# Will this change to a Trainium2 kernel pass its check?

The kernel runs 3 model parts in a row (llama1b, internvit, internlm) on the 8 cores of one Trainium2 chip. It is written with Tile and Bass and kept as a source tree under src/, which a build step joins into one file. The check builds it, runs it in the instruction-level simulator with the race detector on, and compares the outputs with a reference. The source before the change passes.

## The change

~~~diff
--- a/src/common/collect.py
+++ b/src/common/collect.py
@@ -18,17 +18,14 @@
                 arrivals = sum(route(base, r)[0].bit_count() * len(pieces(r)) for r in range(CORES))
                 handle.wait_inc(handle.sems[0], arrivals, acquire=[whole])
 class Collector:
-    def __init__(self, k, name, out):
-        self.k, self.out, self.tiles = k, out, out.shape[0] // 128
-        self.parts = {}
-        self.name = name
-    def send(self, cols, parts):
-        whole = self.k.nc.dram_tensor(f"{self.name}_{cols.start}", [self.out.shape[0], cols.stop - cols.start], BF16)
-        view = whole[:, :].rearrange("(j r i) f -> r j i f", j=self.tiles, r=CORES)
-        to_first(self.k, whole[:, :], lambda rank: [(view[rank, j : j + n], t[row : row + n * RUN, :]) for t, row, j, n in parts])
-        self.parts[cols.start] = whole, cols
-        return whole
-    def store(self, start):
-        nc, (whole, cols) = self.k.nc, self.parts[start]
-        nc.sync.dma_start(out=self.out[:, cols], in_=whole[:, :], cond=nc.sync.partition_id() == 0)
+    def __init__(self, k, name, out, width):
+        self.k, self.out, self.tiles, self.width = k, out, out.shape[0] // 128, width
+        self.whole = [k.nc.dram_tensor(f"{name}_{b}", [out.shape[0], width], BF16) for b in range(out.shape[1] // width)]
+    def send(self, block, parts):
+        whole = self.whole[block][:, :]
+        view = whole.rearrange("(j r i) f -> r j i f", j=self.tiles, r=CORES)
+        to_first(self.k, whole, lambda rank: [(view[rank, j : j + n], t[row : row + n * RUN, :]) for t, row, j, n in parts])
+    def store(self, block):
+        nc, cols = self.k.nc, slice(block * self.width, (block + 1) * self.width)
+        nc.sync.dma_start(out=self.out[:, cols], in_=self.whole[block][:, :], cond=nc.sync.partition_id() == 0)
 
--- a/src/internlm/plan.py
+++ b/src/internlm/plan.py
@@ -1,7 +1,7 @@
 from src.internlm.config import D, HID, KD, KH
 PLAN = [
     ("m.w_gate0", 8 * HID, 2, "l.up1b", "m.up"), ("m.w_up0", 8 * HID, 2, "l.up1b", "m.up"), ("m.w_gate1", 8 * HID, 2, "l.down1", "m.up"),
-    ("m.w_up1", 8 * HID, 2, "l.down1", "m.up"), ("m.w_down", 2 * D * 2, 4, "v.attn", "m.down"),
+    ("m.w_up1", 8 * HID, 2, "l.down1", "m.up"), ("m.w_down", 2 * D * 2, 4, "v.down", "m.down"),
     ("m.h", 2048, 1, "v.up", "v.down"), ("m.junk", 2048, 1, "v.up", "v.down"), ("m.own", 8 * 32, 1, "v.up", "v.down"),
     ("m.all", 8 * 256, 1, "v.up", "v.down"), ("m.hT", KD * 192, 1, "v.down", "m.up"),
     ("m.g", HID * 4, 1, "m.up", "m.up"), ("m.hid", HID * 2, 1, "m.up", "m.up"), ("m.hidT", KH * 192, 1, "m.up", "m.down"),
--- a/src/llama1b/qkv.py
+++ b/src/llama1b/qkv.py
@@ -49,7 +49,7 @@
     yield from [None] * 2
     yield from rope.scaled(k, s, 1)
 def turning(k, s, c, dst, ps, scale, swaps):
-    flat = rope.flat(k, ps[:], scale)
+    flat = rope.flat(k, ps[:], scale, k.nc.scalar if c else k.nc.vector)
     yield
     swapped = swaps.get([P, HALF])
     rope.swap(k, s, flat, swapped[:])
--- a/src/llama1b/rope.py
+++ b/src/llama1b/rope.py
@@ -37,9 +37,12 @@
         s.tables[c].append(arena.get("l.trigR", [P, HALF], F32))
         nc.vector.tensor_tensor(out=s.tables[c][-1][:], in0=flat[:, c * HALF : (c + 1) * HALF], in1=ps[:], op=ALU.mult)
     yield
-def flat(k, src, scale):
+def flat(k, src, scale, engine):
     out = k.arena.get("l.qb", [P, HALF], BF16)
-    k.nc.scalar.mul(out[:], src, scale)
+    if engine is k.nc.scalar:
+        engine.mul(out[:], src, scale)
+    else:
+        engine.tensor_scalar(out=out[:], in0=src, scalar1=scale, scalar2=None, op0=ALU.mult)
     return out
 def swap(k, s, src, ps):
     k.nc.tensor.matmul(ps, lhsT=s.perm[:], rhs=src[:], start=True, stop=True)
--- a/src/schedule.py
+++ b/src/schedule.py
@@ -52,15 +52,16 @@
     k.consts.vectors(k, 3)
     attend.start(k, s)
     with opened(k, [attend.dst(s, 0)]) as x:
-        weave(attend.run(k, s, 0), qkv.run(k, s, 1, 5), 5)
+        rest = qkv.run(k, s, 1, 5)
+        weave_steps(attend.run(k, s, 0), rest, 4, 18)
         attend.send(x, s, 0)
     enter("l.attn1")
     attention = attend.run(k, s, 1)
     with opened(k, oproj.landing(k, s, 0), 4) as x:
-        advance(attention, 5)
-        o = oproj.run(k, s, 0, x, 6)
-        advance(o, 33)
-        weave(attention, o, 1, 0, 5)
+        drain(rest)
+        advance(attention, 3)
+        drain(oproj.run(k, s, 0, x, 6))
+    advance(attention, 3)
     return attention
 def llama_mlp(k, s, v, m, attention):
     enter = k.arena.enter
@@ -93,6 +94,8 @@
     with opened(k, v_norm.landing(k, v, 0), 2) as x:
         down.total(k, s, 0, 0, Banks(k.arena, "total", 6, 2))
         weave(ups, v_norm.run(k, v, 0, s.y[0], "internvit_g_a", "internvit_b_a", 6, x), 0.1)
+    s.out = collect.Collector(k, "y0", k.outs[0], WIDE)
+    s.out.send(0, [(s.y[0], place(0, 0) * 64, 0, 3)])
     enter("l.up1b")
     m_weights.up(k, m, 0)
     up.section(k, s, 1, range(4, 8), Banks(k.arena, "gu", 0, 6), 3)
@@ -112,8 +115,6 @@
     for half in range(2):
         with opened(k, down.landing(k, s, half, 1), 2) as x:
             down.send(x, s, half, 1)
-    s.out = collect.Collector(k, "y0", k.outs[0])
-    s.out.send(slice(0, WIDE), [(s.y[0], place(h, 0) * 64, 3 * h, 3) for h in range(2)])
     drain(v_qkv.run(k, v, 0, banks))
     k.warm.run(7, 6)
     enter("v.qkv")
@@ -123,7 +124,6 @@
     enter, x0 = k.arena.enter, s.y[0]
     enter("v.attn")
     v_weights.rows(k, v, "v.rows_m", ("b_down", "ls_m"))
-    m_weights.down(k, m)
     v_attend.start(k, v)
     v_oproj.start(k, v)
     attention = v_attend.run(k, v)
@@ -158,23 +158,25 @@
         v_down.total(k, v, [1], sums)
         weave(ups, m_norm.rows(k, m, v.y[:32, :], 6, x), 0.2)
     enter("v.down")
-    s.out.send(slice(WIDE, 2 * WIDE), [(s.y[1], place(h, 1) * 64, 3 * h, 3) for h in range(2)])
-    for start in (0, WIDE):
-        s.out.store(start)
+    m_weights.down(k, m)
+    s.out.send(0, [(s.y[0], place(1, 0) * 64, 3, 3)])
+    s.out.send(1, [(s.y[1], place(h, 1) * 64, 3 * h, 3) for h in range(2)])
+    for block in range(2):
+        s.out.store(block)
     with opened(k, [v.recv[:, 1:5, :]]) as x:
         v_down.section(k, v, [2, 3, 4, 5], banks)
         v_down.send(x, v, [2, 3, 4, 5])
     m_norm.gain(k, m)
 def finish(k, v, m):
-    y1, sums, cols = collect.Collector(k, "y1", k.outs[1]), Banks(k.arena, "sum", 4, 2), slice(0, 1024)
+    y1, sums = collect.Collector(k, "y1", k.outs[1], 1024), Banks(k.arena, "sum", 4, 2)
     k.arena.enter("m.up")
     ups = m_up.run(k, m)
     advance(ups, 32)
     v_down.total(k, v, [2], sums)
     v_down.total(k, v, [3, 4, 5], sums)
-    whole = y1.send(cols, [(v.y, 16, 0, 2), (v.y, 64, 2, 3)])
+    y1.send(0, [(v.y, 16, 0, 2), (v.y, 64, 2, 3)])
     y1.store(0)
-    m_down.residual(k, m, whole)
+    m_down.residual(k, m, y1.whole[0])
     drain(ups)
     k.arena.enter("m.down")
     m_down.run(k, m)
~~~

## Review

The change moves a collect send earlier, moves the m.w_down load later, reorders attention and output projection, and puts a scaling on the vector engine. This look asks how to_first counts arrivals and which engine and semaphores it uses in src/common/collect.py.

~~~text
$ cat -n src/common/collect.py | sed -n '1,40p'
1	from concourse import mybir
2	from concourse.replica_groups import get_dma_mask_from_physical, logical_to_physical_core_id
3	from src.common.base import BF16, CORES, GROUP
4	from src.common.owners import RUN
5	def route(base, rank):
6	    first = logical_to_physical_core_id(base)
7	    return get_dma_mask_from_physical(logical_to_physical_core_id(base + rank), first), first
8	def to_first(k, whole, pieces):
9	    tc = k.tc
10	    with tc.collective(replica_groups=GROUP, shared_outs=[whole], sems=1, stream="out", alternate_barrier_sems=True) as handle:
11	        for arm in tc.SwitchCoreId([mybir.EngineType.Pool], n=128):
12	            rank = arm.logical % CORES
13	            base = arm.logical - rank
14	            mask, first = route(base, rank)
15	            for dst, src in pieces(rank):
16	                handle.remote_dma(dst, src, remote_sem=handle.sems[0], pid=first % CORES, routing_id=arm.pa.rid, dma_engine_mask=mask)
17	            if rank == 0:
18	                arrivals = sum(route(base, r)[0].bit_count() * len(pieces(r)) for r in range(CORES))
19	                handle.wait_inc(handle.sems[0], arrivals, acquire=[whole])
20	class Collector:
21	    def __init__(self, k, name, out):
22	        self.k, self.out, self.tiles = k, out, out.shape[0] // 128
23	        self.parts = {}
24	        self.name = name
25	    def send(self, cols, parts):
26	        whole = self.k.nc.dram_tensor(f"{self.name}_{cols.start}", [self.out.shape[0], cols.stop - cols.start], BF16)
27	        view = whole[:, :].rearrange("(j r i) f -> r j i f", j=self.tiles, r=CORES)
28	        to_first(self.k, whole[:, :], lambda rank: [(view[rank, j : j + n], t[row : row + n * RUN, :]) for t, row, j, n in parts])
29	        self.parts[cols.start] = whole, cols
30	        return whole
31	    def store(self, start):
32	        nc, (whole, cols) = self.k.nc, self.parts[start]
33	        nc.sync.dma_start(out=self.out[:, cols], in_=whole[:, :], cond=nc.sync.partition_id() == 0)
~~~

This look asks in what order the source before the change runs the phases in src/schedule.py, up to l.up0b.

~~~text
$ cat -n src/schedule.py | sed -n '1,80p'
1	from contextlib import ExitStack
2	from types import SimpleNamespace
3	from concourse import mybir
4	from src.common import collect, consts
5	from src.common.arena import Arena, Banks
6	from src.common.base import BF16, P
7	from src.common.exchange import opened
8	from src.common.pipeline import Pipelines
9	from src.common.stream import Stream
10	from src.common.warm import Warmer
11	from src.common.order import advance, drain, weave, weave_steps
12	from src.internlm import down as m_down
13	from src.internlm import norm as m_norm
14	from src.internlm import plan as m_plan
15	from src.internlm import up as m_up
16	from src.internlm import weights as m_weights
17	from src.internvit import attend as v_attend
18	from src.internvit import down as v_down
19	from src.internvit import norm as v_norm
20	from src.internvit import oproj as v_oproj
21	from src.internvit import plan as v_plan
22	from src.internvit import qkv as v_qkv
23	from src.internvit import up as v_up
24	from src.internvit import weights as v_weights
25	from src.internvit.config import KH, N
26	from src.llama1b import attend, down, load, oproj, plan, qkv, rope, up, weights
27	from src.llama1b.config import WIDE, place
28	ORDER = "load l.qkv l.attn0 l.attn1 l.up0 l.up0b l.down0 l.up1 l.up1b l.down1 v.qkv v.attn v.oproj v.up v.down m.up m.down end".split()
29	IN_ORDER = {mybir.EngineType.PE, mybir.EngineType.Activation, mybir.EngineType.DVE, mybir.EngineType.Pool, mybir.EngineType.SP}
30	def llama_attention(k, s):
31	    enter, s.hA, s.hid, s.x1, s.recv, s.send = k.arena.enter, [], [], [], {}, {}
32	    k.warm = Warmer(k)
33	    load.fetch(k, s)
34	    weights.qkv(k, s)
35	    load.fetch_rest(k, s)
36	    s.w_gate, s.w_up = [], []
37	    weights.o(k, s)
38	    rope.fetch(k, s)
39	    k.warm.run(7, 10)
40	    k.consts = consts.Consts(k)
41	    k.consts.fetch_vectors(k)
42	    load.start(k, s)
43	    load.factors(k, s, 0)
44	    drain(load.run(k, s, 0, Banks(k.arena, "flip", 0, 5)))
45	    load.factors(k, s, 1)
46	    enter("l.qkv")
47	    qkv.start(k, s)
48	    weave(qkv.run(k, s, 0, 0), load.run(k, s, 1, Banks(k.arena, "flip", 3, 2)), 0.25, 24)
49	    enter("l.attn0")
50	    weights.up(k, s, 0)
51	    oproj.residual(k, s)
52	    k.consts.vectors(k, 3)
53	    attend.start(k, s)
54	    with opened(k, [attend.dst(s, 0)]) as x:
55	        weave(attend.run(k, s, 0), qkv.run(k, s, 1, 5), 5)
56	        attend.send(x, s, 0)
57	    enter("l.attn1")
58	    attention = attend.run(k, s, 1)
59	    with opened(k, oproj.landing(k, s, 0), 4) as x:
60	        advance(attention, 5)
61	        o = oproj.run(k, s, 0, x, 6)
62	        advance(o, 33)
63	        weave(attention, o, 1, 0, 5)
64	    return attention
65	def llama_mlp(k, s, v, m, attention):
66	    enter = k.arena.enter
67	    enter("l.up0")
68	    up.start(k, s, 0)
69	    ups = up.run(k, s, 0, range(8), Banks(k.arena, "gu", 4, 4), 2)
70	    with opened(k, [attend.dst(s, 1)]) as x:
71	        weave_steps(ups, attention, 0.1, 52)
72	        k.stream.after = s.last_up
73	        weights.up(k, s, 1)
74	        k.stream.after = None
75	        weave(ups, attention, 0.1, 0, 40)
76	        attend.send(x, s, 1)
77	    enter("l.up0b")
78	    with opened(k, oproj.landing(k, s, 1), 4) as x:
79	        advance(ups, 64)
80	        weave(ups, oproj.run(k, s, 1, x, 0), 0.6, 0, 70)
~~~

Schedule lines 1 to 80 show the order up to l.up0b; collect.py shows a Pool switch with a cross-core count on sems[0] of stream "out". This look asks how the next phases open exchanges around the moved sends and the moved m.w_down load.

~~~text
$ cat -n src/schedule.py | sed -n '80,159p'
80	        weave(ups, oproj.run(k, s, 1, x, 0), 0.6, 0, 70)
81	    enter("l.down0")
82	    weights.down(k, s)
83	    with opened(k, down.landing(k, s, 0, 0), 2) as x:
84	        drain(ups)
85	        down.section(k, s, 0, 0, Banks(k.arena, "y", 0, 4))
86	        down.send(x, s, 0, 0)
87	    enter("l.up1")
88	    v_weights.attention(k, v)
89	    s.y = [k.arena.get("l.y0", [P, WIDE], BF16)]
90	    up.start(k, s, 1)
91	    ups = up.run(k, s, 1, range(4), Banks(k.arena, "gu", 0, 4), 2)
92	    advance(ups, 64)
93	    with opened(k, v_norm.landing(k, v, 0), 2) as x:
94	        down.total(k, s, 0, 0, Banks(k.arena, "total", 6, 2))
95	        weave(ups, v_norm.run(k, v, 0, s.y[0], "internvit_g_a", "internvit_b_a", 6, x), 0.1)
96	    enter("l.up1b")
97	    m_weights.up(k, m, 0)
98	    up.section(k, s, 1, range(4, 8), Banks(k.arena, "gu", 0, 6), 3)
99	    enter("l.down1")
100	    v_weights.mlp(k, v)
101	    m_weights.up(k, m, 1)
102	    v_qkv.start(k, v)
103	    banks = Banks(k.arena, "y", 0, 4)
104	    with opened(k, down.landing(k, s, 1, 0), 2) as x:
105	        down.section(k, s, 1, 0, banks)
106	        down.send(x, s, 1, 0)
107	    down.section(k, s, 0, 1, banks)
108	    down.total(k, s, 1, 0, Banks(k.arena, "total", 4, 2))
109	    with opened(k, v_norm.landing(k, v, 1), 2) as x:
110	        weave(down.share(k, s, 1, 1, banks), v_norm.run(k, v, 1, s.y[0], "internvit_g_a", "internvit_b_a", 6, x), 0.15)
111	    banks = Banks(k.arena, "vqkv", 0, 4)
112	    for half in range(2):
113	        with opened(k, down.landing(k, s, half, 1), 2) as x:
114	            down.send(x, s, half, 1)
115	    s.out = collect.Collector(k, "y0", k.outs[0])
116	    s.out.send(slice(0, WIDE), [(s.y[0], place(h, 0) * 64, 3 * h, 3) for h in range(2)])
117	    drain(v_qkv.run(k, v, 0, banks))
118	    k.warm.run(7, 6)
119	    enter("v.qkv")
120	    v_weights.rows(k, v, "v.rows_a", ("b_o", "ls_a"))
121	    drain(v_qkv.run(k, v, 1, banks))
122	def internvit_attention(k, s, v, m):
123	    enter, x0 = k.arena.enter, s.y[0]
124	    enter("v.attn")
125	    v_weights.rows(k, v, "v.rows_m", ("b_down", "ls_m"))
126	    m_weights.down(k, m)
127	    v_attend.start(k, v)
128	    v_oproj.start(k, v)
129	    attention = v_attend.run(k, v)
130	    with opened(k, [v.mixA[0][:]]) as x:
131	        advance(attention, 10)
132	        v_attend.send(x, v, 0)
133	    with opened(k, [v.mixA[1][:]]) as x:
134	        drain(attention)
135	        v_attend.send(x, v, 1)
136	    enter("v.oproj")
137	    s.y.append(k.arena.get("l.y1", [P, WIDE], BF16))
138	    for half in range(2):
139	        down.total(k, s, half, 1, Banks(k.arena, "total", 2, 2))
140	    with opened(k, v_norm.landing(k, v, 0), 2) as x:
141	        drain(v_oproj.run(k, v, 0, x0, 7))
142	        weave(v_oproj.run(k, v, 1, x0, 6), v_norm.run(k, v, 0, v.x1, "internvit_g_m", "internvit_b_m", 0, x), 0.25)
143	    k.warm.run(1, 6)
144	def internvit_mlp(k, s, v, m):
145	    enter = k.arena.enter
146	    enter("v.up")
147	    v.hid = k.arena.get("v.hid", [P, KH, N], BF16)
148	    v_down.start(k, v)
149	    banks, sums = Banks(k.arena, "up", 0, 4), Banks(k.arena, "sum", 4, 2)
150	    with opened(k, v_norm.landing(k, v, 1), 2) as x:
151	        weave(v_up.run(k, v, 0, banks), v_norm.run(k, v, 1, v.x1, "internvit_g_m", "internvit_b_m", 6, x), 0.2)
152	    with opened(k, [v.recv[:, 0:1, :]]) as x:
153	        drain(v_down.share(k, v, [1], banks))
154	        v_down.send(x, v, [1])
155	    k.warm.run(7, 6)
156	    ups = v_up.run(k, v, 1, banks)
157	    with opened(k, m_norm.landing(k, m)) as x:
158	        v_down.total(k, v, [1], sums)
159	        weave(ups, m_norm.rows(k, m, v.y[:32, :], 6, x), 0.2)
~~~

This look asks how finish and the kernel's main function close src/schedule.py, and which Tile settings they choose.

~~~text
$ cat -n src/schedule.py | sed -n '160,235p'
160	    enter("v.down")
161	    s.out.send(slice(WIDE, 2 * WIDE), [(s.y[1], place(h, 1) * 64, 3 * h, 3) for h in range(2)])
162	    for start in (0, WIDE):
163	        s.out.store(start)
164	    with opened(k, [v.recv[:, 1:5, :]]) as x:
165	        v_down.section(k, v, [2, 3, 4, 5], banks)
166	        v_down.send(x, v, [2, 3, 4, 5])
167	    m_norm.gain(k, m)
168	def finish(k, v, m):
169	    y1, sums, cols = collect.Collector(k, "y1", k.outs[1]), Banks(k.arena, "sum", 4, 2), slice(0, 1024)
170	    k.arena.enter("m.up")
171	    ups = m_up.run(k, m)
172	    advance(ups, 32)
173	    v_down.total(k, v, [2], sums)
174	    v_down.total(k, v, [3, 4, 5], sums)
175	    whole = y1.send(cols, [(v.y, 16, 0, 2), (v.y, 64, 2, 3)])
176	    y1.store(0)
177	    m_down.residual(k, m, whole)
178	    drain(ups)
179	    k.arena.enter("m.down")
180	    m_down.run(k, m)
181	def run(tc, ins, outs):
182	    with ExitStack() as stack:
183	        k = SimpleNamespace(tc=tc, nc=tc.nc, ins=ins, outs=outs, exchanges=0, stream=Stream(tc), pipelines=Pipelines(tc))
184	        k.arena = Arena(tc, stack, consts.PLAN + plan.PLAN + v_plan.PLAN + m_plan.PLAN, ORDER)
185	        stack.enter_context(tc.manual_schedule(engines=IN_ORDER))
186	        s, v, m = SimpleNamespace(), SimpleNamespace(hA={}), SimpleNamespace(w_gate=[], w_up=[])
187	        llama_mlp(k, s, v, m, llama_attention(k, s))
188	        internvit_attention(k, s, v, m)
189	        internvit_mlp(k, s, v, m)
190	        finish(k, v, m)
~~~

This look asks what advance, drain, weave and weave_steps do with their numbers, which decides the new order of attention steps.

~~~text
$ cat -n src/common/order.py | sed -n '1,70p'
1	from concourse import mybir
2	def behind(tc, later, earlier):
3	    info = mybir.DependencyInfo(mybir.DependencyClass.Sync, mybir.DependencyReason.DATA)
4	    bare = lambda x: x if isinstance(x, mybir.Instruction) else x.ins
5	    tc.add_manual_dep(bare(later), bare(earlier).name, info, reason="order by hand")
6	def drain(*stages):
7	    for stage in stages:
8	        for _ in stage:
9	            pass
10	def advance(stage, steps):
11	    for _ in range(steps):
12	        next(stage, None)
13	def weave_steps(main, side, rate, steps):
14	    due = 0.0
15	    for _ in range(steps):
16	        next(main, None)
17	        due += rate
18	        while due >= 1:
19	            due -= 1
20	            next(side, None)
21	def weave(main, side, rate, skip=0, steps=10**6):
22	    due = 0.0
23	    for n in range(steps):
24	        if next(main, main) is main:
25	            break
26	        due += rate if n >= skip else 0
27	        while due >= 1:
28	            due -= 1
29	            next(side, None)
30	    drain(side)
~~~

Phase names such as l.up1b bound the life of each planned tile. This look asks how src/common/arena.py places tiles, what enter does, and how Banks hands out PSUM banks.

~~~text
$ cat -n src/common/arena.py | sed -n '1,80p'
1	from random import Random
2	from src.common.base import F32, size_of
3	LIMIT = 207 * 1024
4	ALIGN = 64
5	BANK = 2048
6	def up(n):
7	    return -(-n // ALIGN) * ALIGN
8	def fit(rows, at):
9	    placed, where, out = [], {}, []
10	    for row in rows:
11	        name, size, copies, first, last = row
12	        total, a, b = up(size) * copies, at[first], at[last]
13	        offset = 0
14	        for lo, hi in sorted((o, o + n) for o, n, c, d in placed if not (d < a or b < c)):
15	            if offset + total <= lo:
16	                break
17	            offset = max(offset, hi)
18	        placed.append((offset, total, a, b))
19	        where[name] = (offset, up(size), copies)
20	        if offset + total > LIMIT:
21	            out.append(row)
22	    return where, out
23	def pack(rows, order):
24	    at, dice = {stage: i for i, stage in enumerate(order)}, Random(1)
25	    rows = sorted(rows, key=lambda r: -up(r[1]) * r[2])
26	    for _ in range(3000):
27	        where, out = fit(rows, at)
28	        if not out:
29	            return where
30	        row = dice.choice(out)
31	        n = rows.index(row)
32	        rows.insert(dice.randrange(max(n, 1)), rows.pop(n))
33	    live = {s: sum(up(r[1]) * r[2] for r in rows if at[r[3]] <= at[s] <= at[r[4]]) for s in order}
34	    raise AssertionError(f"the buffers do not fit; bytes live in each stage: {live}")
35	class Arena:
36	    def __init__(self, tc, stack, rows, order):
37	        self.where, self.order, self.now = pack(rows, order), order, 0
38	        self.life = {name: (order.index(first), order.index(last)) for name, _, _, first, last in rows}
39	        self.sbuf = stack.enter_context(tc.sbuf_pool(name="arena", bufs=1))
40	        self.psum = stack.enter_context(tc.psum_pool(name="banks", bufs=1))
41	        self.turn = {}
42	    def enter(self, stage):
43	        self.now = self.order.index(stage)
44	    def get(self, name, shape, dtype):
45	        first, last = self.life[name]
46	        assert first <= self.now <= last, f"{name} in stage {self.order[self.now]}"
47	        offset, size, copies = self.where[name]
48	        n = self.turn[name] = self.turn.get(name, -1) + 1
49	        free = size_of(dtype)
50	        for d in shape[1:]:
51	            free *= d
52	        assert free <= size, f"{name}: {free} > {size} bytes"
53	        return self.sbuf.tile(list(shape), dtype, offset=offset + n % copies * size, name=name.replace(".", "_"))
54	    def bank(self, first, shape, dtype=F32, name="bank"):
55	        return self.psum.tile(list(shape), dtype, offset=first * BANK, name=name)
56	class Banks:
57	    def __init__(self, arena, name, first, count, width=1):
58	        self.arena, self.name, self.width = arena, name, width
59	        self.starts, self.n = list(range(first, first + count, width)), 0
60	    def get(self, shape, dtype=F32):
61	        start = self.starts[self.n % len(self.starts)]
62	        self.n += 1
63	        return self.arena.bank(start, shape, dtype, self.name)
~~~

The attention generator is advanced by new counts of steps. This look asks on which banks src/llama1b/attend.py runs the attention.

~~~text
$ cat -n src/llama1b/attend.py | sed -n '1,80p'
1	from src.common import owners
2	from src.common.attention import Attention
3	from src.common.base import BF16, CORES, P
4	from src.llama1b.config import HALF, HEADS, TILES
5	def start(k, s):
6	    nc, arena = k.nc, k.arena
7	    s.mixT = [arena.get("l.mixT", [P, CORES, 2, owners.OWN], BF16) for _ in range(2)]
8	    s.mixO = [arena.get("l.mixO", [P, 2 * HALF + owners.RUN], BF16) for _ in range(2)]
9	    for mix in s.mixO:
10	        nc.gpsimd.memset(mix[:, 2 * HALF :], 0.0)
11	def run(k, s, half):
12	    nc = k.nc
13	    def put(i, ps):
14	        j = i % 3 * owners.RUN
15	        for a in range(2):
16	            nc.scalar.copy(s.mixT[half][:, :, a, j : j + owners.RUN], ps[:, a, :].rearrange("p (r i) -> p r i", i=owners.RUN))
17	    banks = ((0, 1), (2, 3), (4,)) if half == 0 else ((0, 4), (2,), (3,))
18	    q = lambda h, i: s.q[half][:, h // 2, i % 3 * P : (i % 3 + 1) * P]
19	    return Attention(k, "l", HEADS, TILES, q, lambda h, a, b: s.k[:, h % 2, a:b], lambda h, j: s.v[:, j, :], put, True, lambda i: banks, 8 if half else 10**6).run(range(3 * half, 3 * half + 3))
20	def dst(s, half):
21	    return s.mixO[half][:, : 2 * HALF].rearrange("p (r m) -> p r m", r=CORES)
22	def send(x, s, half):
23	    x.scatter((dst(s, half), s.mixT[half][:].rearrange("p s a m -> p s (a m)"), "R p S m -> S p R m"))
~~~

The step count of the attention generator decides whether 18 steps exhaust half 0 before attend.send. This look asks how many yields src/common/attention.py makes, and in which order it writes the mix and takes banks.

~~~text
$ cat -n src/common/attention.py | sed -n '1,80p'
1	from src.common.base import ACT, ALU, BF16, F32, P, X, blocks
2	from src.common.flip import flip
3	class Attention:
4	    def __init__(self, k, prefix, heads, tiles, q, key, v, put, causal, banks, single=10**6):
5	        self.kit, self.prefix, self.heads, self.tiles, self.q, self.k, self.v, self.put, self.causal, self.banks = k, prefix, heads, tiles, q, key, v, put, causal, banks
6	        self.single = single
7	    def bank(self, item, which, shape, dtype=F32):
8	        of = self.banks(item["i"])[which] if which else self.banks(item["i"])[0][: 1 if item["n"] >= self.single else None]
9	        return self.kit.arena.bank(of[item["n"] % len(of)], shape, dtype, ("s", "pT", "av")[which])
10	    def keys(self, i):
11	        return (i + 1) * P if self.causal else self.tiles * P
12	    def score(self, item):
13	        kit, i, h = self.kit, item["i"], item["h"]
14	        nc, mm, c, q, keys = kit.nc, kit.nc.tensor.matmul, kit.consts, self.q(h, i), self.keys(i)
15	        s, full = self.bank(item, 0, [P, -(-keys // 512) * 512]), keys - P if self.causal else keys
16	        for a, n in blocks(full, 512):
17	            mm(s[:, a : a + n], lhsT=q, rhs=self.k(h, a, a + n), start=True, stop=True)
18	        if self.causal:
19	            mm(s[:, full:keys], lhsT=q, rhs=self.k(h, full, keys), start=True, stop=False)
20	            mm(s[:, full:keys], lhsT=c.ident[:], rhs=c.mask[:], start=False, stop=True)
21	        top, total = item["stat"][:, 0, h : h + 1], item["stat"][:, 1, h : h + 1]
22	        nc.vector.tensor_reduce(out=top, in_=s[:, :keys], op=ALU.max, axis=X, negate=True)
23	        item["p"] = kit.arena.get(self.prefix + ".p", [P, keys], BF16)
24	        nc.scalar.activation(out=item["p"][:], in_=s[:, :keys], func=ACT.Exp, bias=top, accum_out=total)
25	    def turn(self, item):
26	        kit, keys = self.kit, self.keys(item["i"])
27	        ps = self.bank(item, 1, [P, keys], BF16)
28	        for a, _ in blocks(keys, P):
29	            flip(kit, ps[:, a : a + P], item["p"][:, a : a + P])
30	        item["pT"] = kit.arena.get(self.prefix + ".pT", [P, keys], BF16)
31	        (kit.nc.scalar.copy if item["n"] % 5 in (1, 4) else kit.nc.vector.tensor_copy)(item["pT"][:], ps[:])
32	    def product(self, item):
33	        h, n = item["h"], self.keys(item["i"]) // P
34	        for j in range(n):
35	            self.kit.nc.tensor.matmul(item["av"][:, h * 64 : h * 64 + 64], lhsT=item["pT"][:, j * P : (j + 1) * P], rhs=self.v(h, j), start=j == 0, stop=j == n - 1)
36	    def divide(self, item):
37	        kit, n, stat = self.kit, self.heads, item["stat"]
38	        kit.nc.vector.reciprocal(stat[:, 1, :n], stat[:, 1, :n])
39	        item["mix"] = kit.arena.get(self.prefix + ".mix", [P, n, 64], BF16)
40	        av = item["av"][:].rearrange("p (h e) -> p h e", h=n)
41	        kit.nc.vector.tensor_tensor(out=item["mix"][:], in0=av, in1=stat[:, 1, :n].unsqueeze(2).to_broadcast([P, n, 64]), op=ALU.mult)
42	    def finish(self, item, then):
43	        ps = self.bank(dict(i=then, n=item["n"]), 1, [P, self.heads // 2, P], BF16)
44	        for a in range(self.heads // 2):
45	            flip(self.kit, ps[:, a, :], item["mix"][:, 2 * a : 2 * a + 2, :].rearrange("p h e -> p (h e)"))
46	        self.put(item["i"], ps)
47	    def run(self, tiles):
48	        todo, items = [(i, h) for i in tiles for h in range(self.heads)], []
49	        last = lambda n: 0 <= n < len(todo) and todo[n][1] == self.heads - 1
50	        for n in range(len(todo) + 6):
51	            if last(n - 5):
52	                self.finish(items[n - 5], todo[min(n, len(todo) - 1)][0])
53	            if n < len(todo):
54	                i, h = todo[n]
55	                if h == 0:
56	                    shared = dict(stat=self.kit.arena.get(self.prefix + ".stat", [P, 2, 4], F32), av=self.bank(dict(i=i, n=i), 2, [P, self.heads * 64]))
57	                items.append(dict(i=i, h=h, n=n, **shared))
58	                self.score(items[n])
59	            yield
60	            if 2 <= n < len(todo) + 2:
61	                self.turn(items[n - 2])
62	            if 3 <= n < len(todo) + 3:
63	                self.product(items[n - 3])
64	            if last(n - 3):
65	                self.divide(items[n - 3])
~~~

Attention has 18 yields and finishes half 0 within 18 steps. In half 1 only 6 steps now precede up.run, so items 6 and 7 come during it, and item 7 takes bank 4. This look asks when src/llama1b/up.py holds bank 4.

~~~text
$ cat -n src/llama1b/up.py | sed -n '1,60p'
1	from src.common import owners, pipeline
2	from src.common.base import ACT, ALU, BF16, F32, P
3	from src.llama1b.config import HALF, KH, PARTS
4	def start(k, s, half):
5	    s.hid.append(k.arena.get(f"l.hid{half}", [P, KH, HALF], BF16))
6	def chain(s, half, w, m, parts):
7	    w = w[m // 4]
8	    return [(w[f][:, m % 4 * P : (m % 4 + 1) * P], s.hA[half][p][:, :, f % 4, :]) for p in parts for f in range(PARTS[p].start, PARTS[p].stop)]
9	def run(k, s, half, ms, banks, together):
10	    for first in range(ms[0], ms[-1] + 1, together):
11	        todo = [(m, [banks.get([P, HALF]) for _ in range(2)]) for m in range(first, min(first + together, ms[-1] + 1))]
12	        for parts in ([[p] for p in range(4)] if first == 0 else [range(4)]):
13	            for m, tiles in todo:
14	                for ps, w in zip(tiles, (s.w_gate, s.w_up)):
15	                    for n, (lhsT, rhs) in enumerate(chain(s, half, w, m, parts)):
16	                        s.last_up = k.nc.tensor.matmul(ps[:], lhsT=lhsT, rhs=rhs, start=parts[0] + n == 0, stop=parts[-1] == 3 and n == 4 * len(parts) - 1)
17	                        yield
18	                if parts[-1] == 3:
19	                    temps = [k.arena.get("l.g", [P, HALF], F32) for _ in range(2)]
20	                    for _, step in steps(k, s.hid[half], m, temps):
21	                        step(tiles)
22	def steps(k, hid, m, temps):
23	    nc, (t, g) = k.nc, temps
24	    owner = lambda x: x[:].rearrange("p (r j i) -> p r j i", j=3, i=owners.RUN)
25	    return [
26	        (nc.scalar, lambda ps: nc.scalar.activation(out=t[:], in_=ps[0][:], func=ACT.Tanh, scale=0.5)),
27	        (nc.vector, lambda ps: nc.vector.scalar_tensor_tensor(out=g[:], in0=t[:], scalar=1.0, in1=ps[0][:], op0=ALU.add, op1=ALU.mult)),
28	        (nc.vector, lambda ps: nc.vector.tensor_tensor(out=owners.owner_view(hid[:, m, :], 3), in0=owner(g), in1=owner(ps[1]), op=ALU.mult)),
29	    ]
30	def section(k, s, half, ms, banks, depth):
31	    temps = [[k.arena.get("l.g", [P, HALF], F32) for _ in range(2)] for _ in range(2)]
32	    jobs = []
33	    for n, m in enumerate(ms):
34	        chains = [chain(s, half, w, m, range(4)) for w in (s.w_gate, s.w_up)]
35	        jobs.append(pipeline.Job(chains, steps(k, s.hid[half], m, temps[n % 2]), [s.hid[half], *temps[n % 2]]))
36	    reads = s.hA[half] + [t for w in (s.w_gate, s.w_up) for i in sorted({m // 4 for m in ms}) for t in w[i].pieces]
37	    pipeline.run(k, f"up{half}", jobs, banks, HALF, reads, depth=depth, temps=2)
~~~

Up.py takes banks 4 to 7 at its first step and accumulates in them over 64 steps, so item 7 lands in between. This look asks what docs say of overlapping offsets.

~~~text
$ grep -rnE 'offset=|overlap|releas|deadlock' docs
(library or docs, not printed)
~~~

The grep in docs pointed to the Tile offsets text near line 48 of docs/trainium-docs/programming-models/02-tile.md. This look asks what happens when an older overlapping tile is used after the newer one is written.

~~~text
$ cat -n docs/trainium-docs/programming-models/02-tile.md | sed -n '26,75p'
(library or docs, not printed)
~~~

The early send reads rows of s.y[0] while later totals write the same tile. This look asks how src/llama1b/down.py writes y for each half and block, and on which engines.

~~~text
$ cat -n src/llama1b/down.py | sed -n '1,60p'
1	from src.common import owners, pipeline
2	from src.common.base import ALU, BF16, P
3	from src.common.matmul import chain, links
4	from src.llama1b.config import KH, WIDE, place
5	def landing(k, s, half, block):
6	    s.recv[half, block] = [k.arena.get("l.recv", [P, 3, 512], BF16) for _ in range(2)]
7	    return [t[:] for t in s.recv[half, block]]
8	def products(s, half, block, j, n):
9	    at = block * WIDE + n * 512
10	    return [(s.hid[half][:, f, j * P : (j + 1) * P], s.w_down[f][:, at : at + 512]) for f in range(KH)]
11	def share(k, s, half, block, banks):
12	    send = s.send[half, block] = [k.arena.get("l.send", [P, 3, 512], BF16) for _ in range(2)]
13	    for n in range(2):
14	        for j in range(3):
15	            ps = banks.get([P, 512])
16	            yield from links(k, ps[:], products(s, half, block, j, n))
17	            halve(k, send[n][:, j, :], ps[:], j % 2)
18	def section(k, s, half, block, banks):
19	    send = s.send[half, block] = [k.arena.get("l.send", [P, 3, 512], BF16) for _ in range(2)]
20	    engines, jobs = (k.nc.vector, k.nc.scalar), []
21	    for n in range(2):
22	        for j in range(3):
23	            lane = len(jobs) % 2
24	            step = lambda ps, dst=send[n][:, j, :], lane=lane: halve(k, dst, ps[0][:], lane)
25	            jobs.append(pipeline.Job([products(s, half, block, j, n)], [(engines[lane], step)], [send[n]]))
26	    pipeline.run(k, f"down{half}{block}", jobs, banks, 512, [s.hid[half], *s.w_down.pieces], lanes=2, depth=4)
27	def halve(k, dst, src, lane):
28	    if lane:
29	        return k.nc.scalar.mul(dst, src, 0.5)
30	    return k.nc.vector.tensor_scalar(out=dst, in0=src, scalar1=0.5, scalar2=None, op0=ALU.mult)
31	def scatter(x, s, half, block, n):
32	    x.scatter((s.recv[half, block][n][:], s.send[half, block][n][:], "R (S i) j f -> S (R i) j f"))
33	def send(x, s, half, block):
34	    for n in range(2):
35	        scatter(x, s, half, block, n)
36	def total(k, s, half, block, banks):
37	    nc, at = k.nc, place(half, block) * owners.FOLD
38	    rows = slice(at, at + owners.FOLD)
39	    for n in range(2):
40	        ps, cols = banks.get([P, 512]), slice(n * 512, (n + 1) * 512)
41	        chain(k, ps[rows, :], ((k.consts.picker(j), s.recv[half, block][n][:, j, :]) for j in range(3)), at=at)
42	        nc.vector.tensor_tensor(out=s.y[block][rows, cols], in0=ps[rows, :], in1=s.x1[half][rows, cols], op=ALU.add)
~~~

The 02-tile.md lines state that an offset tile's first write waits for the last use of older tiles on its bytes. The question is whether item 7 on banks 4 and 5 blocks the PE against the up accumulation.

## Verdict

1. The change advances half 1 attention 3 + 3 = 6 steps before l.up0 (items 0 to 5). schedule.py lines 60 and 63 gave 5 + 5 = 10 (items 0 to 9).
2. attend.py line 17 gives scores banks (0, 4), line 19 sets single to 8, and attention.py line 8 keeps item 8 and later on bank 0. The scores that use bank 4, up to item 7, were therefore issued before up.run took banks 4 to 7 (schedule.py line 69).
3. Now item 7 (i = 4, 640 keys, padded to 1024 F32, so banks 4 and 5) is scored inside weave_steps at rate 0.1, near up step 20. up.py lines 11 to 17 take banks 4 to 7 at step 1; the bank 4 chain ends at step 3 x 16 + 4 = 52.
4. Item 7's first matmul must wait for the last use of the gate tile, a read by the vector engine (up.py line 27); that read needs the gate chain's last matmul, which stands behind item 7 on PE. PE is in order (schedule.py lines 29 and 185), so this is a cycle. This risk weighs most and fires.
5. s.y[0]: down.py lines 37 to 42 write separate 64-row halves. The early send reads rows 0 to 47; closed. Ordering of the sends on "out" and the repacking around m.w_down stay open, weighed lower.

Forecast: deadlock.

## The check

~~~text
tile_stack_llama1b_internvit_internlm.py: 41 modules, 1306 lines
E   concourse.bass_interp.DeadlockException: Deadlock detected!
E   Tile s_1246 (needed by I-1247, InstMatmult from src/common/attention.py:17) is waiting for a slot of tag 'offset=8192 bytes=4096 bufs=1 align_bytes=32' of pool 'banks' (bufs=1); live tiles on the bytes of that tag's free slots: gu_1188, gu_1189.
E   If tiles on the same bytes must be live at the same time, give one of them other bytes, for example with offset= or a larger ring window.
Core 0 deadlocked waiting for tile slot s_1246 (space=PSUM, bytes=524288, tag=Some("offset=8192 bytes=4096 bufs=1 align_bytes=32_banks_98")) in I-1247
(cores stuck: [0]; every core's waits and its program are in check.log)
1 failed
~~~

## Finding the cause

The output confirms the cycle on PSUM: s_1246 at offset 8192 waits for gu_1188 and gu_1189. The question is whether the kernel passes when half 1 keeps its scores on bank 0 from item 6 on.

The message names s_1246, 4096 bytes at offset 8192 of the pool of banks (8192 / 2048 = bank 4), needed by the matmul at src/common/attention.py line 17, with gu_1188 and gu_1189 live there. llama_attention now advances half 1 attention by 3 + 3 = 6 steps, where it was 10, so items 6 and later are scored while up.run of l.up0 accumulates in banks 4 to 7. src/llama1b/attend.py line 17 gives odd items bank 4, and line 19 limits only items from 8 on to bank 0. Item 7 thus waits for gate and up tiles whose remaining matmuls stand behind it on the in-order PE. The two advance(attention, 3) lines set this off; the threshold of 8 was not lowered with them.

~~~diff
--- a/src/llama1b/attend.py
+++ b/src/llama1b/attend.py
@@ -16,7 +16,7 @@
             nc.scalar.copy(s.mixT[half][:, :, a, j : j + owners.RUN], ps[:, a, :].rearrange("p (r i) -> p r i", i=owners.RUN))
     banks = ((0, 1), (2, 3), (4,)) if half == 0 else ((0, 4), (2,), (3,))
     q = lambda h, i: s.q[half][:, h // 2, i % 3 * P : (i % 3 + 1) * P]
-    return Attention(k, "l", HEADS, TILES, q, lambda h, a, b: s.k[:, h % 2, a:b], lambda h, j: s.v[:, j, :], put, True, lambda i: banks, 8 if half else 10**6).run(range(3 * half, 3 * half + 3))
+    return Attention(k, "l", HEADS, TILES, q, lambda h, a, b: s.k[:, h % 2, a:b], lambda h, j: s.v[:, j, :], put, True, lambda i: banks, 6 if half else 10**6).run(range(3 * half, 3 * half + 3))
 def dst(s, half):
     return s.mixO[half][:, : 2 * HALF].rearrange("p (r m) -> p r m", r=CORES)
 def send(x, s, half):
~~~

The build should get past the score of item 7, since items 6 to 11 then use bank 0 and its neighbour, away from banks 4 to 7. The kernel likely passes; the uncomputed placement of the tiles is the main doubt.

~~~text
tile_stack_llama1b_internvit_internlm.py: 41 modules, 1306 lines
Relative error of output 0 in the simulator: 4.107e-03
Relative error of output 1 in the simulator: 5.164e-03
Relative error of output 2 in the simulator: 6.535e-03
1 passed
~~~

## Why

The changed src/schedule.py advances half 1 attention by 6 steps before l.up0, where it was 10. Item 7, odd and below the threshold of 8 in src/llama1b/attend.py, is therefore issued on banks 4 and 5 while up.run accumulates in banks 4 to 7, and matmuls that finish those sums stand behind it on the in-order PE. The build stopped: s_1246, at offset 8192 (bank 4), waited with gu_1188 and gu_1189 live. Lowering the threshold to 6, the one edit, moved item 7's score to banks 0 and 1, and that kernel passed. In these runs, 6 steps with threshold 8 failed, while 10 steps with 8 and 6 steps with 6 held: in both that held, no item scored during up.run used bank 4.

Read before the verdict: src/common/collect.py:1-40, src/schedule.py:1-80, src/schedule.py:80-159, src/schedule.py:160-235, src/common/order.py:1-70, src/common/arena.py:1-80, src/llama1b/attend.py:1-80, src/common/attention.py:1-80, src/llama1b/up.py:1-60, docs/trainium-docs/programming-models/02-tile.md:26-75, src/llama1b/down.py:1-60.
